# Will this change to a Trainium2 kernel pass its check?

The kernel runs 3 model parts in a row (llama1b, internvit, internlm) on the 8 cores of one Trainium2 chip. It is written with Tile and Bass and kept as a source tree under src/, which a build step joins into one file. The check builds it, runs it in the instruction-level simulator with the race detector on, and compares the outputs with a reference. The source before the change passes.

## The change

~~~diff
--- a/src/common/collect.py
+++ b/src/common/collect.py
@@ -18,17 +18,14 @@
                 arrivals = sum(route(base, r)[0].bit_count() * len(pieces(r)) for r in range(CORES))
                 handle.wait_inc(handle.sems[0], arrivals, acquire=[whole])
 class Collector:
-    def __init__(self, k, name, out):
-        self.k, self.out, self.tiles = k, out, out.shape[0] // 128
-        self.parts = {}
-        self.name = name
-    def send(self, cols, parts):
-        whole = self.k.nc.dram_tensor(f"{self.name}_{cols.start}", [self.out.shape[0], cols.stop - cols.start], BF16)
-        view = whole[:, :].rearrange("(j r i) f -> r j i f", j=self.tiles, r=CORES)
-        to_first(self.k, whole[:, :], lambda rank: [(view[rank, j : j + n], t[row : row + n * RUN, :]) for t, row, j, n in parts])
-        self.parts[cols.start] = whole, cols
-        return whole
-    def store(self, start):
-        nc, (whole, cols) = self.k.nc, self.parts[start]
-        nc.sync.dma_start(out=self.out[:, cols], in_=whole[:, :], cond=nc.sync.partition_id() == 0)
+    def __init__(self, k, name, out, width):
+        self.k, self.out, self.tiles, self.width = k, out, out.shape[0] // 128, width
+        self.whole = [k.nc.dram_tensor(f"{name}_{b}", [out.shape[0], width], BF16) for b in range(out.shape[1] // width)]
+    def send(self, block, parts):
+        whole = self.whole[block][:, :]
+        view = whole.rearrange("(j r i) f -> r j i f", j=self.tiles, r=CORES)
+        to_first(self.k, whole, lambda rank: [(view[rank, j : j + n], t[row : row + n * RUN, :]) for t, row, j, n in parts])
+    def store(self, block):
+        nc, cols = self.k.nc, slice(block * self.width, (block + 1) * self.width)
+        nc.sync.dma_start(out=self.out[:, cols], in_=self.whole[block][:, :], cond=nc.sync.partition_id() == 0)
 
--- a/src/internlm/plan.py
+++ b/src/internlm/plan.py
@@ -1,7 +1,7 @@
 from src.internlm.config import D, HID, KD, KH
 PLAN = [
     ("m.w_gate0", 8 * HID, 2, "l.up1b", "m.up"), ("m.w_up0", 8 * HID, 2, "l.up1b", "m.up"), ("m.w_gate1", 8 * HID, 2, "l.down1", "m.up"),
-    ("m.w_up1", 8 * HID, 2, "l.down1", "m.up"), ("m.w_down", 2 * D * 2, 4, "v.attn", "m.down"),
+    ("m.w_up1", 8 * HID, 2, "l.down1", "m.up"), ("m.w_down", 2 * D * 2, 4, "v.down", "m.down"),
     ("m.h", 2048, 1, "v.up", "v.down"), ("m.junk", 2048, 1, "v.up", "v.down"), ("m.own", 8 * 32, 1, "v.up", "v.down"),
     ("m.all", 8 * 256, 1, "v.up", "v.down"), ("m.hT", KD * 192, 1, "v.down", "m.up"),
     ("m.g", HID * 4, 1, "m.up", "m.up"), ("m.hid", HID * 2, 1, "m.up", "m.up"), ("m.hidT", KH * 192, 1, "m.up", "m.down"),
--- a/src/llama1b/attend.py
+++ b/src/llama1b/attend.py
@@ -16,7 +16,7 @@
             nc.scalar.copy(s.mixT[half][:, :, a, j : j + owners.RUN], ps[:, a, :].rearrange("p (r i) -> p r i", i=owners.RUN))
     banks = ((0, 1), (2, 3), (4,)) if half == 0 else ((0, 4), (2,), (3,))
     q = lambda h, i: s.q[half][:, h // 2, i % 3 * P : (i % 3 + 1) * P]
-    return Attention(k, "l", HEADS, TILES, q, lambda h, a, b: s.k[:, h % 2, a:b], lambda h, j: s.v[:, j, :], put, True, lambda i: banks, 8 if half else 10**6).run(range(3 * half, 3 * half + 3))
+    return Attention(k, "l", HEADS, TILES, q, lambda h, a, b: s.k[:, h % 2, a:b], lambda h, j: s.v[:, j, :], put, True, lambda i: banks, 6 if half else 10**6).run(range(3 * half, 3 * half + 3))
 def dst(s, half):
     return s.mixO[half][:, : 2 * HALF].rearrange("p (r m) -> p r m", r=CORES)
 def send(x, s, half):
--- a/src/llama1b/qkv.py
+++ b/src/llama1b/qkv.py
@@ -49,7 +49,7 @@
     yield from [None] * 2
     yield from rope.scaled(k, s, 1)
 def turning(k, s, c, dst, ps, scale, swaps):
-    flat = rope.flat(k, ps[:], scale)
+    flat = rope.flat(k, ps[:], scale, k.nc.scalar if c else k.nc.vector)
     yield
     swapped = swaps.get([P, HALF])
     rope.swap(k, s, flat, swapped[:])
--- a/src/llama1b/rope.py
+++ b/src/llama1b/rope.py
@@ -37,9 +37,12 @@
         s.tables[c].append(arena.get("l.trigR", [P, HALF], F32))
         nc.vector.tensor_tensor(out=s.tables[c][-1][:], in0=flat[:, c * HALF : (c + 1) * HALF], in1=ps[:], op=ALU.mult)
     yield
-def flat(k, src, scale):
+def flat(k, src, scale, engine):
     out = k.arena.get("l.qb", [P, HALF], BF16)
-    k.nc.scalar.mul(out[:], src, scale)
+    if engine is k.nc.scalar:
+        engine.mul(out[:], src, scale)
+    else:
+        engine.tensor_scalar(out=out[:], in0=src, scalar1=scale, scalar2=None, op0=ALU.mult)
     return out
 def swap(k, s, src, ps):
     k.nc.tensor.matmul(ps, lhsT=s.perm[:], rhs=src[:], start=True, stop=True)
--- a/src/schedule.py
+++ b/src/schedule.py
@@ -52,15 +52,16 @@
     k.consts.vectors(k, 3)
     attend.start(k, s)
     with opened(k, [attend.dst(s, 0)]) as x:
-        weave(attend.run(k, s, 0), qkv.run(k, s, 1, 5), 5)
+        rest = qkv.run(k, s, 1, 5)
+        weave_steps(attend.run(k, s, 0), rest, 4, 18)
         attend.send(x, s, 0)
     enter("l.attn1")
     attention = attend.run(k, s, 1)
     with opened(k, oproj.landing(k, s, 0), 4) as x:
-        advance(attention, 5)
-        o = oproj.run(k, s, 0, x, 6)
-        advance(o, 33)
-        weave(attention, o, 1, 0, 5)
+        drain(rest)
+        advance(attention, 3)
+        drain(oproj.run(k, s, 0, x, 6))
+    advance(attention, 3)
     return attention
 def llama_mlp(k, s, v, m, attention):
     enter = k.arena.enter
@@ -93,6 +94,8 @@
     with opened(k, v_norm.landing(k, v, 0), 2) as x:
         down.total(k, s, 0, 0, Banks(k.arena, "total", 6, 2))
         weave(ups, v_norm.run(k, v, 0, s.y[0], "internvit_g_a", "internvit_b_a", 6, x), 0.1)
+    s.out = collect.Collector(k, "y0", k.outs[0], WIDE)
+    s.out.send(0, [(s.y[0], place(0, 0) * 64, 0, 3)])
     enter("l.up1b")
     m_weights.up(k, m, 0)
     up.section(k, s, 1, range(4, 8), Banks(k.arena, "gu", 0, 6), 3)
@@ -112,8 +115,6 @@
     for half in range(2):
         with opened(k, down.landing(k, s, half, 1), 2) as x:
             down.send(x, s, half, 1)
-    s.out = collect.Collector(k, "y0", k.outs[0])
-    s.out.send(slice(0, WIDE), [(s.y[0], place(h, 0) * 64, 3 * h, 3) for h in range(2)])
     drain(v_qkv.run(k, v, 0, banks))
     k.warm.run(7, 6)
     enter("v.qkv")
@@ -123,7 +124,6 @@
     enter, x0 = k.arena.enter, s.y[0]
     enter("v.attn")
     v_weights.rows(k, v, "v.rows_m", ("b_down", "ls_m"))
-    m_weights.down(k, m)
     v_attend.start(k, v)
     v_oproj.start(k, v)
     attention = v_attend.run(k, v)
@@ -158,23 +158,25 @@
         v_down.total(k, v, [1], sums)
         weave(ups, m_norm.rows(k, m, v.y[:32, :], 6, x), 0.2)
     enter("v.down")
-    s.out.send(slice(WIDE, 2 * WIDE), [(s.y[1], place(h, 1) * 64, 3 * h, 3) for h in range(2)])
-    for start in (0, WIDE):
-        s.out.store(start)
+    m_weights.down(k, m)
+    s.out.send(0, [(s.y[0], place(1, 0) * 64, 3, 3)])
+    s.out.send(1, [(s.y[1], place(h, 1) * 64, 3 * h, 3) for h in range(2)])
+    for block in range(2):
+        s.out.store(block)
     with opened(k, [v.recv[:, 1:5, :]]) as x:
         v_down.section(k, v, [2, 3, 4, 5], banks)
         v_down.send(x, v, [2, 3, 4, 5])
     m_norm.gain(k, m)
 def finish(k, v, m):
-    y1, sums, cols = collect.Collector(k, "y1", k.outs[1]), Banks(k.arena, "sum", 4, 2), slice(0, 1024)
+    y1, sums = collect.Collector(k, "y1", k.outs[1], 1024), Banks(k.arena, "sum", 4, 2)
     k.arena.enter("m.up")
     ups = m_up.run(k, m)
     advance(ups, 32)
     v_down.total(k, v, [2], sums)
     v_down.total(k, v, [3, 4, 5], sums)
-    whole = y1.send(cols, [(v.y, 16, 0, 2), (v.y, 64, 2, 3)])
+    y1.send(0, [(v.y, 16, 0, 2), (v.y, 64, 2, 3)])
     y1.store(0)
-    m_down.residual(k, m, whole)
+    m_down.residual(k, m, y1.whole[0])
     drain(ups)
     k.arena.enter("m.down")
     m_down.run(k, m)
~~~

## Review

The change splits the y0 gather into a first send before l.up1b and a second in v.down, moves m_weights.down, and reorders attention and rope work. This look asks in what order src/schedule.py places collectives and arena stages.

~~~text
$ cat -n src/schedule.py | sed -n '1,80p'
1	from contextlib import ExitStack
2	from types import SimpleNamespace
3	from concourse import mybir
4	from src.common import collect, consts
5	from src.common.arena import Arena, Banks
6	from src.common.base import BF16, P
7	from src.common.exchange import opened
8	from src.common.pipeline import Pipelines
9	from src.common.stream import Stream
10	from src.common.warm import Warmer
11	from src.common.order import advance, drain, weave, weave_steps
12	from src.internlm import down as m_down
13	from src.internlm import norm as m_norm
14	from src.internlm import plan as m_plan
15	from src.internlm import up as m_up
16	from src.internlm import weights as m_weights
17	from src.internvit import attend as v_attend
18	from src.internvit import down as v_down
19	from src.internvit import norm as v_norm
20	from src.internvit import oproj as v_oproj
21	from src.internvit import plan as v_plan
22	from src.internvit import qkv as v_qkv
23	from src.internvit import up as v_up
24	from src.internvit import weights as v_weights
25	from src.internvit.config import KH, N
26	from src.llama1b import attend, down, load, oproj, plan, qkv, rope, up, weights
27	from src.llama1b.config import WIDE, place
28	ORDER = "load l.qkv l.attn0 l.attn1 l.up0 l.up0b l.down0 l.up1 l.up1b l.down1 v.qkv v.attn v.oproj v.up v.down m.up m.down end".split()
29	IN_ORDER = {mybir.EngineType.PE, mybir.EngineType.Activation, mybir.EngineType.DVE, mybir.EngineType.Pool, mybir.EngineType.SP}
30	def llama_attention(k, s):
31	    enter, s.hA, s.hid, s.x1, s.recv, s.send = k.arena.enter, [], [], [], {}, {}
32	    k.warm = Warmer(k)
33	    load.fetch(k, s)
34	    weights.qkv(k, s)
35	    load.fetch_rest(k, s)
36	    s.w_gate, s.w_up = [], []
37	    weights.o(k, s)
38	    rope.fetch(k, s)
39	    k.warm.run(7, 10)
40	    k.consts = consts.Consts(k)
41	    k.consts.fetch_vectors(k)
42	    load.start(k, s)
43	    load.factors(k, s, 0)
44	    drain(load.run(k, s, 0, Banks(k.arena, "flip", 0, 5)))
45	    load.factors(k, s, 1)
46	    enter("l.qkv")
47	    qkv.start(k, s)
48	    weave(qkv.run(k, s, 0, 0), load.run(k, s, 1, Banks(k.arena, "flip", 3, 2)), 0.25, 24)
49	    enter("l.attn0")
50	    weights.up(k, s, 0)
51	    oproj.residual(k, s)
52	    k.consts.vectors(k, 3)
53	    attend.start(k, s)
54	    with opened(k, [attend.dst(s, 0)]) as x:
55	        weave(attend.run(k, s, 0), qkv.run(k, s, 1, 5), 5)
56	        attend.send(x, s, 0)
57	    enter("l.attn1")
58	    attention = attend.run(k, s, 1)
59	    with opened(k, oproj.landing(k, s, 0), 4) as x:
60	        advance(attention, 5)
61	        o = oproj.run(k, s, 0, x, 6)
62	        advance(o, 33)
63	        weave(attention, o, 1, 0, 5)
64	    return attention
65	def llama_mlp(k, s, v, m, attention):
66	    enter = k.arena.enter
67	    enter("l.up0")
68	    up.start(k, s, 0)
69	    ups = up.run(k, s, 0, range(8), Banks(k.arena, "gu", 4, 4), 2)
70	    with opened(k, [attend.dst(s, 1)]) as x:
71	        weave_steps(ups, attention, 0.1, 52)
72	        k.stream.after = s.last_up
73	        weights.up(k, s, 1)
74	        k.stream.after = None
75	        weave(ups, attention, 0.1, 0, 40)
76	        attend.send(x, s, 1)
77	    enter("l.up0b")
78	    with opened(k, oproj.landing(k, s, 1), 4) as x:
79	        advance(ups, 64)
80	        weave(ups, oproj.run(k, s, 1, x, 0), 0.6, 0, 70)
~~~

This look asks what stands in the second part of src/schedule.py, where the y0 send and the m_weights.down call lie before the change.

~~~text
$ cat -n src/schedule.py | sed -n '81,160p'
81	    enter("l.down0")
82	    weights.down(k, s)
83	    with opened(k, down.landing(k, s, 0, 0), 2) as x:
84	        drain(ups)
85	        down.section(k, s, 0, 0, Banks(k.arena, "y", 0, 4))
86	        down.send(x, s, 0, 0)
87	    enter("l.up1")
88	    v_weights.attention(k, v)
89	    s.y = [k.arena.get("l.y0", [P, WIDE], BF16)]
90	    up.start(k, s, 1)
91	    ups = up.run(k, s, 1, range(4), Banks(k.arena, "gu", 0, 4), 2)
92	    advance(ups, 64)
93	    with opened(k, v_norm.landing(k, v, 0), 2) as x:
94	        down.total(k, s, 0, 0, Banks(k.arena, "total", 6, 2))
95	        weave(ups, v_norm.run(k, v, 0, s.y[0], "internvit_g_a", "internvit_b_a", 6, x), 0.1)
96	    enter("l.up1b")
97	    m_weights.up(k, m, 0)
98	    up.section(k, s, 1, range(4, 8), Banks(k.arena, "gu", 0, 6), 3)
99	    enter("l.down1")
100	    v_weights.mlp(k, v)
101	    m_weights.up(k, m, 1)
102	    v_qkv.start(k, v)
103	    banks = Banks(k.arena, "y", 0, 4)
104	    with opened(k, down.landing(k, s, 1, 0), 2) as x:
105	        down.section(k, s, 1, 0, banks)
106	        down.send(x, s, 1, 0)
107	    down.section(k, s, 0, 1, banks)
108	    down.total(k, s, 1, 0, Banks(k.arena, "total", 4, 2))
109	    with opened(k, v_norm.landing(k, v, 1), 2) as x:
110	        weave(down.share(k, s, 1, 1, banks), v_norm.run(k, v, 1, s.y[0], "internvit_g_a", "internvit_b_a", 6, x), 0.15)
111	    banks = Banks(k.arena, "vqkv", 0, 4)
112	    for half in range(2):
113	        with opened(k, down.landing(k, s, half, 1), 2) as x:
114	            down.send(x, s, half, 1)
115	    s.out = collect.Collector(k, "y0", k.outs[0])
116	    s.out.send(slice(0, WIDE), [(s.y[0], place(h, 0) * 64, 3 * h, 3) for h in range(2)])
117	    drain(v_qkv.run(k, v, 0, banks))
118	    k.warm.run(7, 6)
119	    enter("v.qkv")
120	    v_weights.rows(k, v, "v.rows_a", ("b_o", "ls_a"))
121	    drain(v_qkv.run(k, v, 1, banks))
122	def internvit_attention(k, s, v, m):
123	    enter, x0 = k.arena.enter, s.y[0]
124	    enter("v.attn")
125	    v_weights.rows(k, v, "v.rows_m", ("b_down", "ls_m"))
126	    m_weights.down(k, m)
127	    v_attend.start(k, v)
128	    v_oproj.start(k, v)
129	    attention = v_attend.run(k, v)
130	    with opened(k, [v.mixA[0][:]]) as x:
131	        advance(attention, 10)
132	        v_attend.send(x, v, 0)
133	    with opened(k, [v.mixA[1][:]]) as x:
134	        drain(attention)
135	        v_attend.send(x, v, 1)
136	    enter("v.oproj")
137	    s.y.append(k.arena.get("l.y1", [P, WIDE], BF16))
138	    for half in range(2):
139	        down.total(k, s, half, 1, Banks(k.arena, "total", 2, 2))
140	    with opened(k, v_norm.landing(k, v, 0), 2) as x:
141	        drain(v_oproj.run(k, v, 0, x0, 7))
142	        weave(v_oproj.run(k, v, 1, x0, 6), v_norm.run(k, v, 0, v.x1, "internvit_g_m", "internvit_b_m", 0, x), 0.25)
143	    k.warm.run(1, 6)
144	def internvit_mlp(k, s, v, m):
145	    enter = k.arena.enter
146	    enter("v.up")
147	    v.hid = k.arena.get("v.hid", [P, KH, N], BF16)
148	    v_down.start(k, v)
149	    banks, sums = Banks(k.arena, "up", 0, 4), Banks(k.arena, "sum", 4, 2)
150	    with opened(k, v_norm.landing(k, v, 1), 2) as x:
151	        weave(v_up.run(k, v, 0, banks), v_norm.run(k, v, 1, v.x1, "internvit_g_m", "internvit_b_m", 6, x), 0.2)
152	    with opened(k, [v.recv[:, 0:1, :]]) as x:
153	        drain(v_down.share(k, v, [1], banks))
154	        v_down.send(x, v, [1])
155	    k.warm.run(7, 6)
156	    ups = v_up.run(k, v, 1, banks)
157	    with opened(k, m_norm.landing(k, m)) as x:
158	        v_down.total(k, v, [1], sums)
159	        weave(ups, m_norm.rows(k, m, v.y[:32, :], 6, x), 0.2)
160	    enter("v.down")
~~~

src/schedule.py enters v.oproj at line 136 and v.down at line 160, and no y0 read follows l.down1 and x0 (lines 116 and 123) except in v_oproj calls. This look asks which lifetimes the plans give l.y0, l.y1 and neighbours, since the changed send reads y0 in v.down.

~~~text
$ grep -rnE '^ +\(?"|\("[a-z]+\.|PLAN' src/llama1b/plan.py
2:PLAN = [
3:    ("l.w_q", KD * COLS * 2, 1, "load", "l.attn0"), ("l.w_k", KD * 128, 1, "load", "l.qkv"), ("l.w_kk", KD * 256, 1, "l.qkv", "l.attn0"), ("l.w_v", KD * 128, 1, "load", "l.attn0"),
4:    ("l.w_o", 2 * D * 2, 8, "load", "l.up0b"), ("l.w_gate0", 8 * HID, 2, "l.attn0", "l.up1"), ("l.w_up0", 8 * HID, 2, "l.attn0", "l.up1"),
5:    ("l.w_gate1", 8 * HID, 2, "l.up0", "l.up1b"), ("l.w_up1", 8 * HID, 2, "l.up0", "l.up1b"),
6:    ("l.w_down", 2 * D * 2, 4, "l.down0", "l.down1"),
7:    ("l.x", D * 2, 3, "load", "load"), ("l.x1h", D * 2, 3, "load", "l.qkv"), ("l.junk", D * 2, 1, "load", "l.attn0"), ("l.g_raw", 32, 1, "load", "load"), ("l.g_a", 64, 1, "load", "l.qkv"), ("l.r", 64, 1, "load", "l.attn0"),
8:    ("l.xT0", KD * HALF * 2, 1, "load", "l.qkv"), ("l.xT1", KD * HALF * 2, 1, "load", "l.attn0"), ("l.diag", 512, 3, "load", "l.attn0"),
9:    ("l.trig", TILES * 64, 2, "load", "l.qkv"), ("l.trig4", TILES * 256, 2, "load", "l.qkv"), ("l.trigT", T * 2, 2, "load", "l.attn0"), ("l.trigR", HALF * 4, 4, "load", "l.attn0"),
10:    ("l.qb", HALF * 2, 2, "l.qkv", "l.attn0"), ("l.rot", HALF * 4, 2, "l.qkv", "l.attn0"),
11:    ("l.q", 2 * HALF * 2, 2, "l.qkv", "l.up0"), ("l.k", T * 4, 1, "l.qkv", "l.up0"), ("l.v", TILES * 128, 1, "l.qkv", "l.up0"),
12:    ("l.p", T * 2, 4, "l.attn0", "l.up0"), ("l.pT", T * 2, 3, "l.attn0", "l.up0"), ("l.stat", 32, 4, "l.attn0", "l.up0"), ("l.mix", 512, 2, "l.attn0", "l.up0"),
13:    ("l.mixT", 2 * HALF * 2, 2, "l.attn0", "l.up0"), ("l.mixO", 2 * (2 * HALF + 16), 2, "l.attn0", "l.up0b"), ("l.res", WIDE * 2, 2, "l.attn0", "l.up0b"),
14:    ("l.x1", WIDE * 4, 2, "l.attn1", "v.oproj"), ("l.g_m", WIDE * 2, 2, "l.attn0", "l.up0b"), ("l.h", WIDE * 2, 1, "l.attn1", "l.up0b"), ("l.hT", KD * 48 * 2, 2, "l.attn1", "l.up0b"),
15:    ("l.sq", WIDE, 1, "l.attn1", "l.up0b"), ("l.hA0", 4 * HALF * 2, 4, "l.attn1", "l.down0"), ("l.hA1", 4 * HALF * 2, 4, "l.up0b", "l.up1b"),
16:    ("l.g", HALF * 4, 4, "l.up0", "l.up1b"), ("l.hid0", KH * HALF * 2, 1, "l.up0", "l.down1"), ("l.hid1", KH * HALF * 2, 1, "l.up1", "l.down1"),
17:    ("l.send", 3 * WIDE, 4, "l.down0", "v.qkv"), ("l.recv", 3 * WIDE, 4, "l.down0", "v.oproj"), ("l.y0", WIDE * 2, 1, "l.up1", "end"), ("l.y1", WIDE * 2, 1, "v.oproj", "end"),
~~~

The stage order is known from line 28 of src/schedule.py; the extents of the tiles are not. This look asks how src/common/arena.py places a tile by its lifetime.

~~~text
$ cat -n src/common/arena.py | sed -n '1,80p'
1	from random import Random
2	from src.common.base import F32, size_of
3	LIMIT = 207 * 1024
4	ALIGN = 64
5	BANK = 2048
6	def up(n):
7	    return -(-n // ALIGN) * ALIGN
8	def fit(rows, at):
9	    placed, where, out = [], {}, []
10	    for row in rows:
11	        name, size, copies, first, last = row
12	        total, a, b = up(size) * copies, at[first], at[last]
13	        offset = 0
14	        for lo, hi in sorted((o, o + n) for o, n, c, d in placed if not (d < a or b < c)):
15	            if offset + total <= lo:
16	                break
17	            offset = max(offset, hi)
18	        placed.append((offset, total, a, b))
19	        where[name] = (offset, up(size), copies)
20	        if offset + total > LIMIT:
21	            out.append(row)
22	    return where, out
23	def pack(rows, order):
24	    at, dice = {stage: i for i, stage in enumerate(order)}, Random(1)
25	    rows = sorted(rows, key=lambda r: -up(r[1]) * r[2])
26	    for _ in range(3000):
27	        where, out = fit(rows, at)
28	        if not out:
29	            return where
30	        row = dice.choice(out)
31	        n = rows.index(row)
32	        rows.insert(dice.randrange(max(n, 1)), rows.pop(n))
33	    live = {s: sum(up(r[1]) * r[2] for r in rows if at[r[3]] <= at[s] <= at[r[4]]) for s in order}
34	    raise AssertionError(f"the buffers do not fit; bytes live in each stage: {live}")
35	class Arena:
36	    def __init__(self, tc, stack, rows, order):
37	        self.where, self.order, self.now = pack(rows, order), order, 0
38	        self.life = {name: (order.index(first), order.index(last)) for name, _, _, first, last in rows}
39	        self.sbuf = stack.enter_context(tc.sbuf_pool(name="arena", bufs=1))
40	        self.psum = stack.enter_context(tc.psum_pool(name="banks", bufs=1))
41	        self.turn = {}
42	    def enter(self, stage):
43	        self.now = self.order.index(stage)
44	    def get(self, name, shape, dtype):
45	        first, last = self.life[name]
46	        assert first <= self.now <= last, f"{name} in stage {self.order[self.now]}"
47	        offset, size, copies = self.where[name]
48	        n = self.turn[name] = self.turn.get(name, -1) + 1
49	        free = size_of(dtype)
50	        for d in shape[1:]:
51	            free *= d
52	        assert free <= size, f"{name}: {free} > {size} bytes"
53	        return self.sbuf.tile(list(shape), dtype, offset=offset + n % copies * size, name=name.replace(".", "_"))
54	    def bank(self, first, shape, dtype=F32, name="bank"):
55	        return self.psum.tile(list(shape), dtype, offset=first * BANK, name=name)
56	class Banks:
57	    def __init__(self, arena, name, first, count, width=1):
58	        self.arena, self.name, self.width = arena, name, width
59	        self.starts, self.n = list(range(first, first + count, width)), 0
60	    def get(self, shape, dtype=F32):
61	        start = self.starts[self.n % len(self.starts)]
62	        self.n += 1
63	        return self.arena.bank(start, shape, dtype, self.name)
~~~

The plans give l.y0 a life from l.up1 to end, so y0 does not share its bytes in v.down. l.qb, l.rot, l.trigR, l.xT1 and l.w_v end at l.attn0, and line 46 of src/common/arena.py asserts on a later get. This look asks how weave_steps, weave and advance count steps.

~~~text
$ cat -n src/common/order.py | sed -n '1,60p'
1	from concourse import mybir
2	def behind(tc, later, earlier):
3	    info = mybir.DependencyInfo(mybir.DependencyClass.Sync, mybir.DependencyReason.DATA)
4	    bare = lambda x: x if isinstance(x, mybir.Instruction) else x.ins
5	    tc.add_manual_dep(bare(later), bare(earlier).name, info, reason="order by hand")
6	def drain(*stages):
7	    for stage in stages:
8	        for _ in stage:
9	            pass
10	def advance(stage, steps):
11	    for _ in range(steps):
12	        next(stage, None)
13	def weave_steps(main, side, rate, steps):
14	    due = 0.0
15	    for _ in range(steps):
16	        next(main, None)
17	        due += rate
18	        while due >= 1:
19	            due -= 1
20	            next(side, None)
21	def weave(main, side, rate, skip=0, steps=10**6):
22	    due = 0.0
23	    for n in range(steps):
24	        if next(main, main) is main:
25	            break
26	        due += rate if n >= skip else 0
27	        while due >= 1:
28	            due -= 1
29	            next(side, None)
30	    drain(side)
~~~

weave_steps takes 18 main steps with 4 side steps each, so at most 72 steps of qkv.run fall in l.attn0 and drain(rest) takes what is left in l.attn1, where l.xT1 and l.w_v have ended. The step counts depend on the generators themselves. This look asks how many steps qkv.run yields for half 1 and which tiles it gets or reads in the last of them.

~~~text
$ cat -n src/llama1b/qkv.py | sed -n '1,80p'
1	from src.common.arena import Banks
2	from src.common.base import ACT, BF16, P
3	from src.common.matmul import links
4	from src.llama1b import load, rope
5	from src.llama1b.config import HALF, KD, T, TILES
6	def start(k, s):
7	    arena = k.arena
8	    s.q = [arena.get("l.q", [P, 2, HALF], BF16) for _ in range(2)]
9	    s.k, s.v = arena.get("l.k", [P, 2, T], BF16), arena.get("l.v", [P, TILES, 64], BF16)
10	    for h in range(2):
11	        k.nc.gpsimd.memset(s.k[64 - 64 * h : 128 - 64 * h, h, :], 0.0)
12	    s.w_kk = arena.get("l.w_kk", [P, KD, 2, 64], BF16)
13	    k.nc.vector.tensor_copy(s.w_kk[:], s.w_k[:].unsqueeze(2).to_broadcast([P, KD, 2, 64]))
14	def run(k, s, c, banks):
15	    nc, acc, swaps = k.nc, Banks(k.arena, "qkv", banks, 2), Banks(k.arena, "swap", banks + 2, 1)
16	    heads = [slice(0, 64), slice(64, P)]
17	    parts = [([(rows, s.k[rows, h, c * HALF : (c + 1) * HALF]) for h, rows in enumerate(heads)], lambda f: s.w_kk[:, f].rearrange("p a e -> p (a e)"), 1.0)]
18	    parts += [([(slice(0, P), s.q[c][:, a, :])], lambda f, a=a: s.w_q[:, f, a * P : (a + 1) * P], 0.125) for a in range(2)]
19	    extra, turn = prepare(k, s, c), iter(())
20	    for dst, w, scale in parts:
21	        ps = acc.get([P, HALF])
22	        for f in range(KD):
23	            nc.tensor.matmul(ps[:], lhsT=w(f), rhs=s.xT[c][:, f, :], start=f == 0, stop=f == KD - 1)
24	            if f % 3 == 1:
25	                next(extra, None)
26	            if f in (6, 9):
27	                next(turn, None)
28	            yield
29	        turn = turning(k, s, c, dst, ps, scale, swaps)
30	        next(turn)
31	    for i in range(3):
32	        t, ps = 3 * c + i, acc.get([P, 64])
33	        for n, _ in enumerate(links(k, ps[:], ((s.xT[c][:, f, i * P : (i + 1) * P], s.w_v[:, f, :]) for f in range(KD)))):
34	            if n % 3 == 1:
35	                next(extra, None)
36	            if n in (8, 14):
37	                next(turn, None)
38	            yield
39	        nc.scalar.activation(out=s.v[:, t, :], in_=ps[:], func=ACT.Copy, scale=s.r[:, 1, t : t + 1])
40	def prepare(k, s, c):
41	    if c == 1:
42	        return
43	    yield from rope.prepare(k, s)
44	    load.roots(k, s, 0)
45	    yield
46	    yield from rope.scaled(k, s, 0)
47	    yield from [None] * 6
48	    load.roots(k, s, 1)
49	    yield from [None] * 2
50	    yield from rope.scaled(k, s, 1)
51	def turning(k, s, c, dst, ps, scale, swaps):
52	    flat = rope.flat(k, ps[:], scale)
53	    yield
54	    swapped = swaps.get([P, HALF])
55	    rope.swap(k, s, flat, swapped[:])
56	    yield
57	    rope.turn(k, s.tables[c], dst, flat, swapped[:])
58	    yield
~~~

The attention generator of half 0 is woven with qkv of half 1 in l.attn0; a separate one for half 1 is made in l.attn1. This look asks how src/llama1b/attend.py starts them, which tiles they read and which banks they name.

~~~text
$ cat -n src/llama1b/attend.py | sed -n '1,40p'
1	from src.common import owners
2	from src.common.attention import Attention
3	from src.common.base import BF16, CORES, P
4	from src.llama1b.config import HALF, HEADS, TILES
5	def start(k, s):
6	    nc, arena = k.nc, k.arena
7	    s.mixT = [arena.get("l.mixT", [P, CORES, 2, owners.OWN], BF16) for _ in range(2)]
8	    s.mixO = [arena.get("l.mixO", [P, 2 * HALF + owners.RUN], BF16) for _ in range(2)]
9	    for mix in s.mixO:
10	        nc.gpsimd.memset(mix[:, 2 * HALF :], 0.0)
11	def run(k, s, half):
12	    nc = k.nc
13	    def put(i, ps):
14	        j = i % 3 * owners.RUN
15	        for a in range(2):
16	            nc.scalar.copy(s.mixT[half][:, :, a, j : j + owners.RUN], ps[:, a, :].rearrange("p (r i) -> p r i", i=owners.RUN))
17	    banks = ((0, 1), (2, 3), (4,)) if half == 0 else ((0, 4), (2,), (3,))
18	    q = lambda h, i: s.q[half][:, h // 2, i % 3 * P : (i % 3 + 1) * P]
19	    return Attention(k, "l", HEADS, TILES, q, lambda h, a, b: s.k[:, h % 2, a:b], lambda h, j: s.v[:, j, :], put, True, lambda i: banks, 8 if half else 10**6).run(range(3 * half, 3 * half + 3))
20	def dst(s, half):
21	    return s.mixO[half][:, : 2 * HALF].rearrange("p (r m) -> p r m", r=CORES)
22	def send(x, s, half):
23	    x.scatter((dst(s, half), s.mixT[half][:].rearrange("p s a m -> p s (a m)"), "R p S m -> S p R m"))
~~~

Tile sizes in the plans are given in names such as KD and HALF. This look asks the numbers in src/llama1b/config.py.

~~~text
$ grep -rnE . src/llama1b/config.py
1:from src.common.base import EIGHT
2:NAME = "llama1b"
3:T, D = 768, 2048
4:TILES = T // 128
5:KD = D // 128
6:HEADS = 4
7:COLS = 256
8:HID = 1024
9:KH = HID // 128
10:HALF = 384
11:WIDE = 1024
12:PARTS = [slice(f, f + 4) for f in range(0, KD, 4)]
13:EPS = 1e-6
14:SHARDS = {
15:    "llama1b_w_q": (None, EIGHT), "llama1b_w_k": (None, EIGHT), "llama1b_w_v": (None, EIGHT),
16:    "llama1b_w_gate": (None, EIGHT), "llama1b_w_up": (None, EIGHT), "llama1b_w_down": (EIGHT, None),
17:}
18:def place(half, block):
19:    return half if block == 0 else 1 - half
~~~

The attention generator decides whether 18 steps finish half 0 before its scatter. This look asks how many steps Attention.run yields and when it reads v and k.

~~~text
$ cat -n src/common/attention.py | sed -n '1,60p'
1	from src.common.base import ACT, ALU, BF16, F32, P, X, blocks
2	from src.common.flip import flip
3	class Attention:
4	    def __init__(self, k, prefix, heads, tiles, q, key, v, put, causal, banks, single=10**6):
5	        self.kit, self.prefix, self.heads, self.tiles, self.q, self.k, self.v, self.put, self.causal, self.banks = k, prefix, heads, tiles, q, key, v, put, causal, banks
6	        self.single = single
7	    def bank(self, item, which, shape, dtype=F32):
8	        of = self.banks(item["i"])[which] if which else self.banks(item["i"])[0][: 1 if item["n"] >= self.single else None]
9	        return self.kit.arena.bank(of[item["n"] % len(of)], shape, dtype, ("s", "pT", "av")[which])
10	    def keys(self, i):
11	        return (i + 1) * P if self.causal else self.tiles * P
12	    def score(self, item):
13	        kit, i, h = self.kit, item["i"], item["h"]
14	        nc, mm, c, q, keys = kit.nc, kit.nc.tensor.matmul, kit.consts, self.q(h, i), self.keys(i)
15	        s, full = self.bank(item, 0, [P, -(-keys // 512) * 512]), keys - P if self.causal else keys
16	        for a, n in blocks(full, 512):
17	            mm(s[:, a : a + n], lhsT=q, rhs=self.k(h, a, a + n), start=True, stop=True)
18	        if self.causal:
19	            mm(s[:, full:keys], lhsT=q, rhs=self.k(h, full, keys), start=True, stop=False)
20	            mm(s[:, full:keys], lhsT=c.ident[:], rhs=c.mask[:], start=False, stop=True)
21	        top, total = item["stat"][:, 0, h : h + 1], item["stat"][:, 1, h : h + 1]
22	        nc.vector.tensor_reduce(out=top, in_=s[:, :keys], op=ALU.max, axis=X, negate=True)
23	        item["p"] = kit.arena.get(self.prefix + ".p", [P, keys], BF16)
24	        nc.scalar.activation(out=item["p"][:], in_=s[:, :keys], func=ACT.Exp, bias=top, accum_out=total)
25	    def turn(self, item):
26	        kit, keys = self.kit, self.keys(item["i"])
27	        ps = self.bank(item, 1, [P, keys], BF16)
28	        for a, _ in blocks(keys, P):
29	            flip(kit, ps[:, a : a + P], item["p"][:, a : a + P])
30	        item["pT"] = kit.arena.get(self.prefix + ".pT", [P, keys], BF16)
31	        (kit.nc.scalar.copy if item["n"] % 5 in (1, 4) else kit.nc.vector.tensor_copy)(item["pT"][:], ps[:])
32	    def product(self, item):
33	        h, n = item["h"], self.keys(item["i"]) // P
34	        for j in range(n):
35	            self.kit.nc.tensor.matmul(item["av"][:, h * 64 : h * 64 + 64], lhsT=item["pT"][:, j * P : (j + 1) * P], rhs=self.v(h, j), start=j == 0, stop=j == n - 1)
36	    def divide(self, item):
37	        kit, n, stat = self.kit, self.heads, item["stat"]
38	        kit.nc.vector.reciprocal(stat[:, 1, :n], stat[:, 1, :n])
39	        item["mix"] = kit.arena.get(self.prefix + ".mix", [P, n, 64], BF16)
40	        av = item["av"][:].rearrange("p (h e) -> p h e", h=n)
41	        kit.nc.vector.tensor_tensor(out=item["mix"][:], in0=av, in1=stat[:, 1, :n].unsqueeze(2).to_broadcast([P, n, 64]), op=ALU.mult)
42	    def finish(self, item, then):
43	        ps = self.bank(dict(i=then, n=item["n"]), 1, [P, self.heads // 2, P], BF16)
44	        for a in range(self.heads // 2):
45	            flip(self.kit, ps[:, a, :], item["mix"][:, 2 * a : 2 * a + 2, :].rearrange("p h e -> p (h e)"))
46	        self.put(item["i"], ps)
47	    def run(self, tiles):
48	        todo, items = [(i, h) for i in tiles for h in range(self.heads)], []
49	        last = lambda n: 0 <= n < len(todo) and todo[n][1] == self.heads - 1
50	        for n in range(len(todo) + 6):
51	            if last(n - 5):
52	                self.finish(items[n - 5], todo[min(n, len(todo) - 1)][0])
53	            if n < len(todo):
54	                i, h = todo[n]
55	                if h == 0:
56	                    shared = dict(stat=self.kit.arena.get(self.prefix + ".stat", [P, 2, 4], F32), av=self.bank(dict(i=i, n=i), 2, [P, self.heads * 64]))
57	                items.append(dict(i=i, h=h, n=n, **shared))
58	                self.score(items[n])
59	            yield
60	            if 2 <= n < len(todo) + 2:
~~~

The steps of the v part of qkv.run come from links in src/common/matmul.py. This look asks whether links yields once per pair.

~~~text
$ cat -n src/common/matmul.py | sed -n '1,14p'
1	def links(k, ps, pairs, start=True, stop=True, at=None):
2	    pairs = list(pairs)
3	    where = {} if at is None else {"tile_position": (0, at)}
4	    for n, (lhsT, rhs) in enumerate(pairs):
5	        k.nc.tensor.matmul(ps, lhsT=lhsT, rhs=rhs, start=start and n == 0, stop=stop and n == len(pairs) - 1, **where)
6	        yield
7	def chain(*args, **named):
8	    for _ in links(*args, **named):
9	        pass
~~~

links yields once per pair, so qkv.run has 48 plus 48 steps against 72 taken. Lines 50-59 of src/common/attention.py show 18 iterations. This look asks whether the remaining lines add a yield.

~~~text
$ cat -n src/common/attention.py | sed -n '59,80p'
59	            yield
60	            if 2 <= n < len(todo) + 2:
61	                self.turn(items[n - 2])
62	            if 3 <= n < len(todo) + 3:
63	                self.product(items[n - 3])
64	            if last(n - 3):
65	                self.divide(items[n - 3])
~~~

The remaining lines add no yield, so half 0 ends within 18 steps, before its scatter. The early send reads y0 rows of half 0 and a later down.total writes y0 for half 1. This look asks which rows of y0 src/llama1b/down.py writes and on which engines.

~~~text
$ cat -n src/llama1b/down.py | sed -n '1,60p'
1	from src.common import owners, pipeline
2	from src.common.base import ALU, BF16, P
3	from src.common.matmul import chain, links
4	from src.llama1b.config import KH, WIDE, place
5	def landing(k, s, half, block):
6	    s.recv[half, block] = [k.arena.get("l.recv", [P, 3, 512], BF16) for _ in range(2)]
7	    return [t[:] for t in s.recv[half, block]]
8	def products(s, half, block, j, n):
9	    at = block * WIDE + n * 512
10	    return [(s.hid[half][:, f, j * P : (j + 1) * P], s.w_down[f][:, at : at + 512]) for f in range(KH)]
11	def share(k, s, half, block, banks):
12	    send = s.send[half, block] = [k.arena.get("l.send", [P, 3, 512], BF16) for _ in range(2)]
13	    for n in range(2):
14	        for j in range(3):
15	            ps = banks.get([P, 512])
16	            yield from links(k, ps[:], products(s, half, block, j, n))
17	            halve(k, send[n][:, j, :], ps[:], j % 2)
18	def section(k, s, half, block, banks):
19	    send = s.send[half, block] = [k.arena.get("l.send", [P, 3, 512], BF16) for _ in range(2)]
20	    engines, jobs = (k.nc.vector, k.nc.scalar), []
21	    for n in range(2):
22	        for j in range(3):
23	            lane = len(jobs) % 2
24	            step = lambda ps, dst=send[n][:, j, :], lane=lane: halve(k, dst, ps[0][:], lane)
25	            jobs.append(pipeline.Job([products(s, half, block, j, n)], [(engines[lane], step)], [send[n]]))
26	    pipeline.run(k, f"down{half}{block}", jobs, banks, 512, [s.hid[half], *s.w_down.pieces], lanes=2, depth=4)
27	def halve(k, dst, src, lane):
28	    if lane:
29	        return k.nc.scalar.mul(dst, src, 0.5)
30	    return k.nc.vector.tensor_scalar(out=dst, in0=src, scalar1=0.5, scalar2=None, op0=ALU.mult)
31	def scatter(x, s, half, block, n):
32	    x.scatter((s.recv[half, block][n][:], s.send[half, block][n][:], "R (S i) j f -> S (R i) j f"))
33	def send(x, s, half, block):
34	    for n in range(2):
35	        scatter(x, s, half, block, n)
36	def total(k, s, half, block, banks):
37	    nc, at = k.nc, place(half, block) * owners.FOLD
38	    rows = slice(at, at + owners.FOLD)
39	    for n in range(2):
40	        ps, cols = banks.get([P, 512]), slice(n * 512, (n + 1) * 512)
41	        chain(k, ps[rows, :], ((k.consts.picker(j), s.recv[half, block][n][:, j, :]) for j in range(3)), at=at)
42	        nc.vector.tensor_tensor(out=s.y[block][rows, cols], in0=ps[rows, :], in1=s.x1[half][rows, cols], op=ALU.add)
~~~

total in src/llama1b/down.py writes y0 by the rows of each half. The identity test in flat stays open, and the packing was not worked. The question is how the check ends.

## Verdict

1. 72 of 96 steps of qkv.run for half 1 fall in l.attn0. The last 24 read l.xT1, l.w_v and l.r in l.attn1, where l.hA0 starts. They get no arena tile, so line 46 of arena.py does not fire. The packing was not worked, so this stays open and weighs most.
2. Attention half 0 has 18 iterations (attention.py lines 50-65), so 18 steps finish it before the scatter. drain(rest) writes s.v before half 1 starts.
3. Half 1 advances 3 plus 3 steps, so items 0 to 5 are scored; single=6 starts later scores at bank 0, where their 1024 columns fill banks 0 and 1, away from gu banks 4 to 7.
4. y0 lives to end. The first send reads the rows of half 0, and down.total for half 1 writes the rows of half 1. The second send fills j 3 to 5. Each send counts its own arrivals.
5. m.w_down is fetched and planned in v.down, and m_down.run reads it later.
6. The identity of nc.scalar in flat is open; likely stable. The verdict is that it passes.

Forecast: passes.

## The check

~~~text
tile_stack_llama1b_internvit_internlm.py: 41 modules, 1306 lines
Relative error of output 0 in the simulator: 4.107e-03
Relative error of output 1 in the simulator: 5.164e-03
Relative error of output 2 in the simulator: 6.535e-03
1 passed
~~~

## What the pass rests on

The check passed with relative errors of 4.107e-03, 5.164e-03 and 6.535e-03. The deferred steps of qkv.run write s.v for tiles 4 and 5, which attention half 1 reads. The question is whether the kernel fails without the drain that places these writes ahead of the reads.

The line drain(rest) in l.attn1 runs the last 24 of 96 steps of qkv.run for half 1 ahead of attention half 1. They finish the value matmuls of tile 4, make those of tile 5, and write s.v for both. Without it Attention.product reads s.v of tiles 4 and 5 (attention.py line 35) where this kernel has not written it, so the bytes are unwritten or belong to an earlier tensor there. The kernel should fail with a bad read on the tensor engine.

~~~diff
--- a/src/schedule.py
+++ b/src/schedule.py
@@ -58,7 +58,6 @@
     enter("l.attn1")
     attention = attend.run(k, s, 1)
     with opened(k, oproj.landing(k, s, 0), 4) as x:
-        drain(rest)
         advance(attention, 3)
         drain(oproj.run(k, s, 0, x, 6))
     advance(attention, 3)
~~~

Bad read: the build should succeed, then the simulator should stop at a matmul of Attention.product, src/common/attention.py line 35, reading l_v as uninitialized or potentially conflicting with an earlier tensor.

~~~text
tile_stack_llama1b_internvit_internlm.py: 41 modules, 1305 lines
E   concourse.bass_interp.WorkerFailure: Worker process crashed during simulation: 1 (exit code 1), 2 (exit code 1), 3 (exit code 1), 4 (exit code 1), 5 (exit code 1), 6 (exit code 1), 7 (exit code 1), 8 (exit code 1)
E   Worker 1 raised RuntimeError: I-1153: start=True matmul into s_1151 clears the has_written bits of its PSUM bank on partitions 0-127 while an accumulation group is still open there (no stop=True yet): that group's next start=False matmul would overwrite its partial sums instead of accumulating
E   caused by RuntimeError: in instruction I-1153: OpDebugInfo(OpDebugInfoData { op_name: None, tensorizer_id: None, filename: Some("tile_stack_llama1b_internvit_internlm.py"), lineno: Some(526), bass_funcname: Some("common_attention__Attention.score"), kernel_name: Some("test_tile_stack_llama1b_internvit_internlm:timed_kernel"), 
E   (The other workers' errors are in this exception's `raised`, and on stderr.)
1 failed
~~~

## Why

The changed kernel passed. In src/schedule.py, drain(rest) issues the last 24 of the 96 steps of qkv.run for half 1 before attention half 1 advances, and so closes the group of value tile 4, left open in bank 5 after 8 of its 16 matmuls. Without that line the run failed in Attention.score, at a start=True matmul into a bank with an open group. The message does not name that group; by the code, the score of item 5 spans banks 4 and 5. The runs do not isolate the arena packing or the split y0 sends. The try slipped in expecting a bad read of s.v in Attention.product. In these runs, the kernel held with half 1's value matmuls all issued before its attention's scores, and failed with a part of them left out.

Read before the verdict: src/schedule.py:1-80, src/schedule.py:81-160, src/common/arena.py:1-80, src/common/order.py:1-60, src/llama1b/qkv.py:1-80, src/llama1b/attend.py:1-40, src/common/attention.py:1-60, src/common/matmul.py:1-14, src/common/attention.py:59-80, src/llama1b/down.py:1-60.
